# Will this change to a Trainium2 kernel pass its check?

The kernel runs 3 model parts in a row (dcn, ernie, nllbd) on the 8 cores of one Trainium2 chip. It is written with Tile and Bass and kept as a source tree under src/, which a build step joins into one file. The check builds it, runs it in the instruction-level simulator with the race detector on, and compares the outputs with a reference. The source before the change passes.

## The change

~~~diff
--- a/src/common/arena.py
+++ b/src/common/arena.py
@@ -1,7 +1,7 @@
 from dataclasses import dataclass
 from src.common.dims import BANK, BANKS, P, size_of
 ALIGN = 32
-MARGIN = 2.0
+MARGIN = 10.0
 OVERLAP = 4.0
 @dataclass(frozen=True)
 class Stage:
--- a/src/common/exchange.py
+++ b/src/common/exchange.py
@@ -51,7 +51,7 @@
             self._send_deferred()
             assert name in self.arrival or not self.kit.long_done, f"{name} is never sent"
             if name not in self.arrival:
-                yield 0.0, 1.0
+                yield 0.0, 1.0, 0.0
         yield from self.kit.clock.until(self.arrival[name], share)
     def swap_pairs(self, name: str, pieces: list) -> None:
         out, sem = self.landings[name], self.sem[name]
--- a/src/common/kit.py
+++ b/src/common/kit.py
@@ -19,6 +19,7 @@
         self.rank = self.tc.nc.sync.partition_id()
         self.parity = self.rank % 2
         self.parity_dve = self.tc.nc.vector.partition_id() % 2
+        self.fill = None
         self.net = None
         self.vec = None
     def enter(self, stage: str) -> None:
--- a/src/common/mm.py
+++ b/src/common/mm.py
@@ -33,9 +33,9 @@
     tokens = ps.shape[0]
     pairs = [(ones[:1, :tokens], row) for row in rows] + [(lhsT(k), weight(k)) for k in range(k_tiles)]
     return accumulate(nc, ps, pairs)
-def scale_rows(kit, weight, k_tiles: int, gain: str) -> None:
+def scale_rows(kit, weight, k_tiles: int, gain: str, multiply) -> None:
     for k in range(k_tiles):
-        kit.nc.scalar.mul(out=weight[:, k, :], in_=weight[:, k, :], mul=kit.vec.col(gain, k))
+        multiply(weight[:, k, :], weight[:, k, :], kit.vec.col(gain, k))
 def warm(kit, microseconds: float) -> None:
     some, n = kit.sb("warm"), 256
     count = int(microseconds / busy(1, n))
--- a/src/common/weave.py
+++ b/src/common/weave.py
@@ -4,20 +4,32 @@
     def until(self, when: float, share: float = 0.0):
         yield 0.0, max(0.0, when - self.now), share
 REST = 2.5
-def weave(clock: Clock, long, fill, warm, at_end) -> None:
+LEAST = 1.8
+class Fill:
+    def __init__(self, clock: Clock, chain):
+        self.clock, self.chain, self.light, self.ready = clock, chain, False, 0.0
+    def spend(self, budget: float, end: float, only_light: bool) -> None:
+        while budget > 0.0 and self.ready < max(end, self.clock.now + 0.1) and not (only_light and not self.light):
+            self.clock.now = max(self.clock.now, self.ready)
+            unit = next(self.chain, None)
+            if unit is None:
+                return
+            busy, gap, *network = unit
+            if network:
+                self.ready = self.clock.now + gap
+            else:
+                budget -= busy + gap
+                self.clock.now += busy + gap
+def weave(clock: Clock, long, fill: Fill, warm, at_end) -> None:
     for busy, gap, *share in long:
         clock.now += busy
-        end, left = clock.now + gap, share[0] if share else 0.0
-        while left > 0.0:
-            unit = next(fill, None)
-            if unit is None:
-                break
-            left -= unit[0] + unit[1]
-            clock.now += unit[0] + unit[1]
+        end = clock.now + gap
+        if share:
+            fill.spend(share[0], end, False)
+        elif gap >= LEAST:
+            fill.spend(gap, end, True)
         warm(end - clock.now - REST)
         clock.now = max(clock.now, end)
     at_end()
-    for busy, gap, *_ in fill:
-        clock.now += busy + gap
-        warm(gap - REST)
+    fill.spend(1e9, 1e9, False)
 
--- a/src/ernie/attention.py
+++ b/src/ernie/attention.py
@@ -45,10 +45,10 @@
     for j, first in [*units, (None, None)]:
         if j is not None:
             probs = probabilities(j, first)
-            yield busy(group * (j + 2), P), 1.8 if c.fills else 0.4
+            yield busy(group * (j + 2), P), 1.0 if c.fills else 0.4
         if before:
             turned(*before)
-            yield busy(group * (before[0] + 1), P), 0.6 if c.fills else 0.2
+            yield busy(group * (before[0] + 1), P), 0.4 if c.fills else 0.2
         if to_mix is not None:
             mixed(to_mix)
             yield busy(to_mix + 1, 2 * P), 0.0
--- a/src/plan.py
+++ b/src/plan.py
@@ -7,14 +7,14 @@
 LONG = [
     ("dcn.in", 0, 8), ("dcn.c0", 8, 13), ("dcn.d1", 12, 22), ("dcn.c1", 21, 27), ("dcn.d2", 26, 36),
     ("dcn.d3", 35, 40), ("dcn.c2", 39, 52), ("ernie.norm", 51, 63), ("ernie.qkv.a", 60, 69),
-    ("ernie.attn.a", 66, 82), ("ernie.o.a", 79, 100), ("ernie.up.a", 97, 107), ("ernie.down.a", 104, 124),
-    ("ernie.out.a", 121, 126), ("nllbd.in", 123, 138), ("nllbd.qkv", 135, 139), ("nllbd.attn", 136, 150),
-    ("nllbd.o", 147, 155), ("nllbd.cq", 152, 161), ("nllbd.cattn", 158, 171), ("nllbd.co", 168, 175),
-    ("nllbd.up", 172, 191), ("nllbd.down", 188, 193), ("nllbd.out", 190, 235), ("end", 232, 235),
+    ("ernie.attn.a", 66, 82), ("ernie.o.a", 79, 98), ("ernie.up.a", 96, 106), ("ernie.down.a", 103, 125),
+    ("ernie.out.a", 122, 127), ("nllbd.in", 124, 138), ("nllbd.qkv", 135, 140), ("nllbd.attn", 137, 150),
+    ("nllbd.o", 147, 155), ("nllbd.cq", 152, 161), ("nllbd.cattn", 158, 169), ("nllbd.co", 166, 174),
+    ("nllbd.up", 171, 187), ("nllbd.down", 184, 189), ("nllbd.out", 186, 217), ("end", 214, 217),
 ]
 FILL = [
-    ("ernie.qkv.b", 69, 90), ("ernie.attn.b", 87, 144), ("nllbd.mem", 140, 165), ("ernie.o.b", 162, 201),
-    ("ernie.up.b", 198, 216), ("ernie.down.b", 213, 232), ("ernie.out.b", 229, 235), ("end.fill", 232, 235),
+    ("ernie.qkv.b", 69, 90), ("ernie.attn.b", 87, 120), ("nllbd.mem", 117, 143), ("ernie.o.b", 140, 180),
+    ("ernie.up.b", 178, 197), ("ernie.down.b", 194, 213), ("ernie.out.b", 210, 217), ("end.fill", 214, 217),
 ]
 STAGES = [Stage(*s) for s in LONG] + [Stage(*s, fills=True) for s in FILL]
 FIRST, LAST = "dcn.in", "end"
--- a/src/schedule.py
+++ b/src/schedule.py
@@ -3,7 +3,7 @@
 from src.common.kit import Kit
 from src.common.mm import scale_rows, warm
 from src.common.vectors import Vectors
-from src.common.weave import weave
+from src.common.weave import Fill, weave
 from src.dcn import cross, deep, tail
 from src.dcn import enter as dcn_enter
 from src.ernie import attention, mlp, oproj, qkv, rope
@@ -23,7 +23,8 @@
         landings |= {name: outputs.landing(kit, name, blocks) for name, blocks in OUTPUTS.items()}
         with exchange.opened(kit, landings) as kit.net:
             dcn(kit)
-            weave(kit.clock, long_chain(kit), filling_chain(kit), lambda us: warm(kit, us), kit.end_long)
+            kit.fill = Fill(kit.clock, filling_chain(kit))
+            weave(kit.clock, long_chain(kit), kit.fill, lambda us: warm(kit, us), kit.end_long)
             print("CLOCK", [(n, round(t, 1)) for n, t in kit.log], "end", round(kit.clock.now, 1))
         kit.enter("end")
 def dcn(kit) -> None:
@@ -58,7 +59,7 @@
     yield from stage("ernie.norm", ernie_enter.run(kit, kit.ring(0, 4)))
     kit.vec.turn("ernie.cols", kit.ring(6, 1))
     for name in ("wk", "wq", "wv"):
-        scale_rows(kit, kit.sb(f"ernie.{name}"), 8, "ernie_g_a")
+        scale_rows(kit, kit.sb(f"ernie.{name}"), 8, "ernie_g_a", kit.nc.scalar.mul)
     rope.tables(kit, kit.ring(2, 2))
     kit.vec.turn("nllbd.turned", kit.ring(7, 1))
     yield 2.0, 0.0
@@ -67,19 +68,19 @@
     yield from stage("ernie.qkv.a", qkv.run(kit, kit.ring(4, 4), A))
     yield from stage("ernie.attn.a", attention.attend(kit, A, kit.ring(4, 2), kit.ring(6, 1), kit.ring(7, 1)))
     y0.send(1)
-    yield from landed("ernie.mix.in.a", 9.0)
+    yield from landed("ernie.mix.in.a", 9.5)
     kit.net.window(8.0)
     yield from stage("ernie.o.a", oproj.run(kit, high, A))
     y0.send(2)
     for name in ("wg", "wu"):
-        scale_rows(kit, kit.sb(f"ernie.{name}"), 8, "ernie_g_m")
+        scale_rows(kit, kit.sb(f"ernie.{name}"), 8, "ernie_g_m", kit.nc.vector.tensor_scalar_mul)
     kit.vec.cast("nllbd.direct")
-    yield from landed("ernie.h2T.all.a", 9.0)
+    yield from landed("ernie.h2T.all.a", 9.5)
     kit.net.window(12.0)
     yield from stage("ernie.up.a", mlp.up(kit, high, A))
     yield from stage("ernie.down.a", mlp.down(kit, high, A))
     y0.own()
-    yield from landed("ernie.part.in.a", 12.0)
+    yield from landed("ernie.part.in.a", 16.0)
     yield from stage("ernie.out.a", ernie_leave.run(kit, high, A))
     yield from stage("nllbd.in", nllbd_enter.run(kit))
     y0.send(2)
@@ -90,7 +91,7 @@
     yield from stage("nllbd.qkv", narrow.qkv(kit, high))
     yield from stage("nllbd.attn", attend.own(kit, high))
     y0.send(2)
-    yield from landed("nllbd.mix.own", 7.0)
+    yield from landed("nllbd.mix.own", 6.0)
     kit.net.window(18.0)
     yield from stage("nllbd.o", residual.run(kit, high, "o", kit.sb("nllbd.in")))
     yield from stage("nllbd.cq", narrow.norm(kit, high, kit.sb("nllbd.x"), "c"))
@@ -98,7 +99,7 @@
     yield from stage("nllbd.cattn", attend.cross(kit, high))
     y0.send(1)
     y1.send(1)
-    yield from landed("nllbd.mix.cross", 5.0)
+    yield from landed("nllbd.mix.cross", 4.0)
     kit.net.window(14.0)
     yield from stage("nllbd.co", residual.run(kit, high, "co", kit.sb("nllbd.x")))
     yield from stage("nllbd.up", narrow.norm(kit, high, kit.sb("nllbd.x"), "m"))
@@ -106,26 +107,29 @@
     y0.finish()
     y1.own()
     y1.finish()
-    yield from landed("nllbd.hid.all", 9.0)
+    yield from landed("nllbd.hid.all", 6.0)
     kit.net.window(99.0)
     yield from stage("nllbd.down", nllbd_mlp.down(kit, high))
     yield from stage("nllbd.out", nllbd_leave.send(kit))
-    yield from landed("nllbd.last.all", 8.0)
+    yield from landed("nllbd.last.all", 6.0)
     nllbd_leave.finish(kit)
 def filling_chain(kit):
     low, most, landed = kit.ring(0, 4), kit.ring(0, 5), kit.net.landed
-    def stage(name: str, chain):
+    def stage(name: str, chain, light: bool = False):
+        kit.fill.light = light
+        yield 0.0, 0.0
         kit.enter(name)
         yield from chain
     yield from landed("ernie.hT.all.b")
     yield from stage("ernie.qkv.b", qkv.run(kit, low, B))
     yield from stage("ernie.attn.b", attention.attend(kit, B, kit.ring(0, 4), kit.ring(4, 1), kit.ring(5, 1)))
-    yield from stage("nllbd.mem", memory.run(kit, low))
+    yield from stage("nllbd.mem", memory.run(kit, low), light=True)
     yield from landed("ernie.mix.in.b")
     yield from stage("ernie.o.b", oproj.run(kit, most, B))
+    kit.fill.light = True
     yield from landed("ernie.h2T.all.b")
-    yield from stage("ernie.up.b", mlp.up(kit, most, B))
-    yield from stage("ernie.down.b", mlp.down(kit, most, B))
+    yield from stage("ernie.up.b", mlp.up(kit, most, B), light=True)
+    yield from stage("ernie.down.b", mlp.down(kit, most, B), light=True)
     yield from landed("ernie.part.in.b")
     yield from stage("ernie.out.b", ernie_leave.run(kit, most, B))
     kit.enter("end.fill")
~~~

## Review

The change sets MARGIN from 2.0 to 10.0 in src/common/arena.py, beside an OVERLAP of 4.0. How do the arena's lines use MARGIN, OVERLAP and the stage times to place tiles?

~~~text
$ cat -n src/common/arena.py | sed -n '1,80p'
1	from dataclasses import dataclass
2	from src.common.dims import BANK, BANKS, P, size_of
3	ALIGN = 32
4	MARGIN = 2.0
5	OVERLAP = 4.0
6	@dataclass(frozen=True)
7	class Stage:
8	    name: str
9	    start: float
10	    end: float
11	    fills: bool = False
12	@dataclass(frozen=True)
13	class Slot:
14	    name: str
15	    shape: tuple
16	    dtype: object
17	    born: str
18	    dies: str
19	    copies: int = 1
20	    @property
21	    def stride(self) -> int:
22	        n = size_of(self.dtype)
23	        for d in self.shape[1:]:
24	            n *= d
25	        return -(-n // ALIGN) * ALIGN
26	    @property
27	    def nbytes(self) -> int:
28	        return self.stride * self.copies
29	def place(slots: list[Slot], stages: list[Stage]) -> tuple[dict[str, int], int]:
30	    at = {s.name: (i, s) for i, s in enumerate(stages)}
31	    life = {}
32	    for s in slots:
33	        (a, born), (b, dies) = at[s.born], at[s.dies]
34	        assert s.name not in life and born.start <= dies.end, s.name
35	        life[s.name] = (a, born, b, dies)
36	    def before(x, y) -> bool:
37	        (_, _, end, dies), (start, born, _, _) = x, y
38	        if dies.fills == born.fills:
39	            return end < start and dies.end <= born.start + OVERLAP
40	        return dies.end + MARGIN <= born.start
41	    def apart(x, y) -> bool:
42	        return before(x, y) or before(y, x)
43	    done: list[tuple[int, int, tuple]] = []
44	    offsets = {}
45	    for slot in sorted(slots, key=lambda s: (-s.nbytes, life[s.name][0], life[s.name][2])):
46	        mine = life[slot.name]
47	        busy = sorted((lo, hi) for lo, hi, other in done if not apart(mine, other))
48	        start = 0
49	        for lo, hi in busy:
50	            if start + slot.nbytes <= lo:
51	                break
52	            start = max(start, hi)
53	        offsets[slot.name] = start
54	        done.append((start, start + slot.nbytes, mine))
55	    return offsets, max(hi for _, hi, _ in done)
56	class Ring:
57	    def __init__(self, arena: "Arena", first: int, count: int):
58	        assert first + count <= BANKS
59	        self.arena, self.first, self.count, self.turn = arena, first, count, 0
60	    def next(self, shape, dtype, name: str = "ps"):
61	        nbytes = size_of(dtype)
62	        for d in shape[1:]:
63	            nbytes *= d
64	        wide = -(-nbytes // BANK)
65	        if self.turn % self.count + wide > self.count:
66	            self.turn = 0
67	        bank = self.first + self.turn % self.count
68	        self.turn = (self.turn + wide) % self.count
69	        return self.arena.bank(bank, shape, dtype, name)
70	class Arena:
71	    def __init__(self, sbuf, psum, slots: list[Slot], stages: list[Stage], limit: int):
72	        self.sbuf, self.psum = sbuf, psum
73	        self.slots = {s.name: s for s in slots}
74	        self.offsets, self.total = place(slots, stages)
75	        assert self.total <= limit, f"the plan takes {self.total} bytes of a partition, {limit} are there"
76	        self.tiles: dict[tuple[str, int], object] = {}
77	    def sb(self, name: str, copy: int = 0):
78	        slot = self.slots[name]
79	        copy %= slot.copies
80	        if (name, copy) not in self.tiles:
~~~

The change rewrites some stage windows in src/plan.py, which the arena presumably takes as input. Which stages and loads does src/plan.py list?

~~~text
$ cat -n src/plan.py | sed -n '1,80p'
1	from dataclasses import replace
2	from src.common import consts
3	from src.common.arena import Stage
4	from src.dcn import plan as dcn
5	from src.ernie import plan as ernie
6	from src.nllbd import plan as nllbd
7	LONG = [
8	    ("dcn.in", 0, 8), ("dcn.c0", 8, 13), ("dcn.d1", 12, 22), ("dcn.c1", 21, 27), ("dcn.d2", 26, 36),
9	    ("dcn.d3", 35, 40), ("dcn.c2", 39, 52), ("ernie.norm", 51, 63), ("ernie.qkv.a", 60, 69),
10	    ("ernie.attn.a", 66, 82), ("ernie.o.a", 79, 100), ("ernie.up.a", 97, 107), ("ernie.down.a", 104, 124),
11	    ("ernie.out.a", 121, 126), ("nllbd.in", 123, 138), ("nllbd.qkv", 135, 139), ("nllbd.attn", 136, 150),
12	    ("nllbd.o", 147, 155), ("nllbd.cq", 152, 161), ("nllbd.cattn", 158, 171), ("nllbd.co", 168, 175),
13	    ("nllbd.up", 172, 191), ("nllbd.down", 188, 193), ("nllbd.out", 190, 235), ("end", 232, 235),
14	]
15	FILL = [
16	    ("ernie.qkv.b", 69, 90), ("ernie.attn.b", 87, 144), ("nllbd.mem", 140, 165), ("ernie.o.b", 162, 201),
17	    ("ernie.up.b", 198, 216), ("ernie.down.b", 213, 232), ("ernie.out.b", 229, 235), ("end.fill", 232, 235),
18	]
19	STAGES = [Stage(*s) for s in LONG] + [Stage(*s, fills=True) for s in FILL]
20	FIRST, LAST = "dcn.in", "end"
21	GROUPS = [*dcn.GROUPS, *ernie.GROUPS, *nllbd.GROUPS]
22	LANDING = "dcn.in"
23	LANDINGS = [s.name for s in (*dcn.landings(LANDING), *ernie.landings(LANDING), *nllbd.landings(LANDING))]
24	def slots():
25	    shared = [*consts.slots(FIRST, LAST, "ernie.qkv.b"), *(slot for group in GROUPS for slot in group.slots())]
26	    return shared + dcn.slots() + dcn.landings(LANDING) + ernie.slots() + ernie.landings(LANDING) + nllbd.slots() + nllbd.landings(LANDING)
27	def loads():
28	    d, e, n = dcn.loads(), ernie.loads(), nllbd.loads()
29	    held = lambda event, *groups: [replace(load, after=event) for group in groups for load in group]
30	    return [
31	        *d["c0"], *d["cols"],
32	        *held("dcn.x", d["d1"][:1]), *d["d1"][1:], *d["c1"], *d["d2"], *d["d3"], *d["rows"], *d["c2"],
33	        *e["cols"], *e["rope"], *e["heads"], *n["vectors"][:1], *e["out"][:2],
34	        *held("ernie.hT.a", e["out"][2:], n["vectors"][1:]),
35	        *held("ernie.mix.a", e["up"]),
36	        *held("ernie.h2T.a", e["down"], n["memory"], n["narrow"]),
37	        *held("nllbd.in", n["own"], n["mlp"][:1]),
38	        *held("nllbd.mix.own", n["cross"], n["mlp"][1:]),
39	    ]
~~~

The lines of src/plan.py showed loads and stages. In which order does src/schedule.py emit the long chain, and which psum rings does it use?

~~~text
$ cat -n src/schedule.py | sed -n '1,80p'
1	from src import plan
2	from src.common import consts, exchange, outputs
3	from src.common.kit import Kit
4	from src.common.mm import scale_rows, warm
5	from src.common.vectors import Vectors
6	from src.common.weave import weave
7	from src.dcn import cross, deep, tail
8	from src.dcn import enter as dcn_enter
9	from src.ernie import attention, mlp, oproj, qkv, rope
10	from src.ernie import enter as ernie_enter
11	from src.ernie import leave as ernie_leave
12	from src.ernie.config import A, B
13	from src.nllbd import attend, memory, narrow, residual
14	from src.nllbd import enter as nllbd_enter
15	from src.nllbd import leave as nllbd_leave
16	from src.nllbd import mlp as nllbd_mlp
17	OUTPUTS = {"out0": 8, "out1.a": A.count} | {f"out1.b{j}": 1 for j in range(B.count)}
18	def run(tc, ins, outs) -> None:
19	    with tc.sbuf_pool(name="sbuf", bufs=1) as sbuf, tc.psum_pool(name="psum", bufs=1) as psum, tc.manual_schedule():
20	        kit = Kit(tc, ins, outs, sbuf, psum, plan.STAGES, plan.slots(), plan.loads())
21	        kit.vec = Vectors(kit, plan.GROUPS)
22	        landings = {name: kit.sb(name)[:] for name in plan.LANDINGS}
23	        landings |= {name: outputs.landing(kit, name, blocks) for name, blocks in OUTPUTS.items()}
24	        with exchange.opened(kit, landings) as kit.net:
25	            dcn(kit)
26	            weave(kit.clock, long_chain(kit), filling_chain(kit), lambda us: warm(kit, us), kit.end_long)
27	            print("CLOCK", [(n, round(t, 1)) for n, t in kit.log], "end", round(kit.clock.now, 1))
28	        kit.enter("end")
29	def dcn(kit) -> None:
30	    consts.make(kit)
31	    dcn_enter.load(kit)
32	    kit.enter("dcn.in")
33	    warm(kit, 5.0)
34	    dcn_enter.turned(kit, kit.ring(1, 4))
35	    warm(kit, 1.0)
36	    kit.vec.turn("dcn.cols", kit.ring(1, 1))
37	    kit.enter("dcn.c0")
38	    cross.run(kit, 0, kit.ring(0, 2))
39	    kit.enter("dcn.d1")
40	    deep.first(kit, kit.ring(2, 4))
41	    kit.enter("dcn.c1")
42	    cross.run(kit, 1, kit.ring(0, 2))
43	    kit.enter("dcn.d2")
44	    deep.second(kit, kit.ring(2, 2))
45	    kit.enter("dcn.d3")
46	    sums = deep.last(kit, kit.ring(4, 4))
47	    kit.enter("dcn.c2")
48	    tail.cross(kit, kit.ring(0, 4))
49	    tail.norm(kit)
50	    tail.finish(kit, sums)
51	def long_chain(kit):
52	    high, landed = kit.ring(6, 2), kit.net.landed
53	    y0 = outputs.Output(kit, "out0", 0, 0, OUTPUTS["out0"], kit.sb("dcn.y")[:])
54	    y1 = outputs.Output(kit, "out1.a", 1, A.cols.start, A.count, kit.sb("ernie.y.a")[:])
55	    def stage(name: str, chain):
56	        kit.enter(name)
57	        yield from chain
58	    yield from stage("ernie.norm", ernie_enter.run(kit, kit.ring(0, 4)))
59	    kit.vec.turn("ernie.cols", kit.ring(6, 1))
60	    for name in ("wk", "wq", "wv"):
61	        scale_rows(kit, kit.sb(f"ernie.{name}"), 8, "ernie_g_a")
62	    rope.tables(kit, kit.ring(2, 2))
63	    kit.vec.turn("nllbd.turned", kit.ring(7, 1))
64	    yield 2.0, 0.0
65	    yield from landed("ernie.hT.all.a")
66	    kit.net.window(12.0)
67	    yield from stage("ernie.qkv.a", qkv.run(kit, kit.ring(4, 4), A))
68	    yield from stage("ernie.attn.a", attention.attend(kit, A, kit.ring(4, 2), kit.ring(6, 1), kit.ring(7, 1)))
69	    y0.send(1)
70	    yield from landed("ernie.mix.in.a", 9.0)
71	    kit.net.window(8.0)
72	    yield from stage("ernie.o.a", oproj.run(kit, high, A))
73	    y0.send(2)
74	    for name in ("wg", "wu"):
75	        scale_rows(kit, kit.sb(f"ernie.{name}"), 8, "ernie_g_m")
76	    kit.vec.cast("nllbd.direct")
77	    yield from landed("ernie.h2T.all.a", 9.0)
78	    kit.net.window(12.0)
79	    yield from stage("ernie.up.a", mlp.up(kit, high, A))
80	    yield from stage("ernie.down.a", mlp.down(kit, high, A))
~~~

Which semaphore and clock rules does src/common/exchange.py use, and what does landed yield to the weave?

~~~text
$ cat -n src/common/exchange.py | sed -n '1,77p'
1	from contextlib import contextmanager
2	from concourse import mybir
3	from concourse.libnrt import get_dma_mask_from_physical
4	from concourse.replica_groups import PhysicalAddress, logical_to_physical_core_id
5	from src.common.dims import CORES, GROUPS
6	POOL = mybir.EngineType.Pool
7	FIXED, RATE = 3.0, 0.15e6
8	ALL_ENGINES = 16
9	def address(arm, rank: int):
10	    logical = arm.logical - arm.logical % CORES + rank
11	    return PhysicalAddress.from_phys(logical_to_physical_core_id(logical, arm.node_id_4), node_id=arm.node_id_4)
12	def target(arm, rank: int) -> dict:
13	    pa = address(arm, rank)
14	    return {"pid": pa.pnc, "routing_id": pa.rid, "dma_engine_mask": get_dma_mask_from_physical(arm.pa.phys, pa.phys)}
15	def incoming(arm, rank: int) -> int:
16	    return get_dma_mask_from_physical(address(arm, rank).phys, arm.pa.phys).bit_count()
17	class Exchange:
18	    def __init__(self, kit, cc, landings: dict):
19	        self.kit, self.cc, self.landings = kit, cc, landings
20	        self.sem = dict(zip(landings, cc.sems, strict=True))
21	        self.arrival: dict[str, float] = {}
22	        self.rings_free, self.window_end = 0.0, 0.0
23	        self.deferred: list = []
24	    def window(self, microseconds: float) -> None:
25	        self.window_end = self.kit.clock.now + microseconds
26	        self._send_deferred()
27	    def _fits(self, name: str) -> bool:
28	        start = max(self.kit.clock.now, self.rings_free)
29	        return self.kit.long_done or start + self.landings[name].nbytes() / RATE < self.window_end
30	    def _send_deferred(self) -> None:
31	        while self.deferred and self._fits(self.deferred[0][0]):
32	            name, src, form = self.deferred.pop(0)
33	            self._broadcast(name, src, False, **form)
34	    def _broadcast(self, name: str, src, fill: bool, **form) -> None:
35	        if fill:
36	            self.deferred.append((name, src, form))
37	            self._send_deferred()
38	            return
39	        out, sem = self.landings[name], self.sem[name]
40	        inc = self.cc.remote_dma_broadcast_einops(out, src, remote_sem=sem, **form)
41	        self.cc.wait_inc(sem, inc, acquire=[out])
42	        start = max(self.kit.clock.now, self.rings_free)
43	        self.rings_free = start + out.nbytes() / RATE
44	        self.arrival[name] = self.rings_free + FIXED
45	    def gather(self, name: str, src, pattern: str, sizes=None, fill: bool = False) -> None:
46	        self._broadcast(name, src, fill, repeat=pattern, sizes=sizes)
47	    def scatter(self, name: str, src, pattern: str, sizes=None, fill: bool = False) -> None:
48	        self._broadcast(name, src, fill, rearrange=pattern, sizes=sizes)
49	    def landed(self, name: str, share: float = 0.0):
50	        while name not in self.arrival:
51	            self._send_deferred()
52	            assert name in self.arrival or not self.kit.long_done, f"{name} is never sent"
53	            if name not in self.arrival:
54	                yield 0.0, 1.0
55	        yield from self.kit.clock.until(self.arrival[name], share)
56	    def swap_pairs(self, name: str, pieces: list) -> None:
57	        out, sem = self.landings[name], self.sem[name]
58	        for arm in self.kit.tc.SwitchCoreId([POOL]):
59	            for piece, src in pieces:
60	                self.cc.remote_dma(piece(out), src, remote_sem=sem, **target(arm, arm.logical % CORES ^ 1))
61	        self.cc.wait_inc(sem, ALL_ENGINES * len(pieces), acquire=[out])
62	    def to_first(self, name: str, piece, src) -> None:
63	        out, sem = self.landings[name], self.sem[name]
64	        for arm in self.kit.tc.SwitchCoreId([POOL]):
65	            rank = arm.logical % CORES
66	            if rank:
67	                self.cc.remote_dma(piece(out, rank), src, remote_sem=sem, **target(arm, 0))
68	        self.rings_free = max(self.kit.clock.now, self.rings_free) + (CORES - 1) * src.nbytes() / RATE
69	    def end_first(self, name: str, pieces: int) -> None:
70	        out, sem = self.landings[name], self.sem[name]
71	        for arm in self.kit.tc.SwitchCoreId([POOL]):
72	            if arm.logical % CORES == 0:
73	                self.cc.wait_inc(sem, pieces * sum(incoming(arm, r) for r in range(1, CORES)), acquire=[out])
74	@contextmanager
75	def opened(kit, landings: dict):
76	    with kit.tc.collective(replica_groups=GROUPS, shared_outs=list(landings.values()), sems=len(landings)) as cc:
77	        yield Exchange(kit, cc, landings)
~~~

Which tiles does src/ernie/plan.py place, from which stage to which stage, and with what shapes?

~~~text
$ cat -n src/ernie/plan.py | sed -n '1,76p'
1	from src.common.arena import Slot
2	from src.common.dims import BF16, CORES, D, F32, HALF, KD, P
3	from src.common.stream import blocks
4	from src.common.vectors import Group
5	from src.ernie import rope
6	from src.ernie.config import A, ALL_HEADS, B, BLOCKS, HEADS, HIDDEN, MINE, TOKENS
7	GROUPS = [Group("ernie.cols", "turned", {"ernie_g_a": D, "ernie_g_m": D}, "dcn.in", "ernie.norm", "ernie.o.a")]
8	KH = HIDDEN // P
9	def chunk_slots(c) -> list[Slot]:
10	    at = lambda name: f"ernie.{name}.{c.name}"
11	    return [
12	        Slot(at("hT"), (P, KD, c.share), BF16, "ernie.norm", "ernie.norm"),
13	        Slot(at("raw"), (P, c.tokens), BF16, at("qkv"), at("qkv"), copies=3),
14	        Slot(at("rope"), (P, c.tokens), BF16, at("qkv"), at("qkv"), copies=4),
15	        Slot(at("vT"), (P, c.tokens), BF16, at("qkv"), at("qkv")),
16	        Slot(at("p"), (P, 1, TOKENS) if c.fills else (P, HEADS, c.tokens), BF16, at("attn"), at("attn"), copies=4 if c.fills else 2),
17	        Slot(at("pT"), (P, c.first + c.count, HEADS, P), BF16, at("attn"), at("attn"), copies=2),
18	        Slot(at("sm"), (P, 3, HEADS), F32, at("attn"), at("attn"), copies=4),
19	        Slot(at("mix"), (P, CORES, HEADS, c.share), BF16, at("attn"), at("attn")),
20	        Slot(at("x1T"), (P, KD, c.share), F32, at("o"), at("out")),
21	        Slot(at("sq"), (P, KD, c.share), BF16, at("o"), at("o")),
22	        Slot(at("ms"), (c.share, 1), F32, at("o"), at("o")),
23	        Slot(at("diag"), (c.share, c.share), F32, at("o"), at("o")),
24	        Slot(at("rstd"), (P, c.share), F32, at("o"), at("o")),
25	        Slot(at("h2T"), (P, KD, c.share), BF16, at("o"), at("o")),
26	        Slot(at("th"), (P, c.tokens), F32, at("up"), at("up"), copies=2),
27	        Slot(at("act"), (P, c.tokens), F32, at("up"), at("up"), copies=2),
28	        Slot(at("hidT"), (P, KH, c.tokens), BF16, at("up"), at("down")),
29	        Slot(at("part"), (P, CORES, KD, c.share), BF16, at("down"), at("down")),
30	        Slot(at("yT"), (P, KD, c.share), BF16, at("out"), at("out")),
31	        Slot(at("y"), (c.share, D), BF16, at("out"), "end" if c is A else "end.fill"),
32	    ]
33	def landings(born: str) -> list[Slot]:
34	    out = []
35	    for c in (A, B):
36	        at = lambda name: f"ernie.{name}.{c.name}"
37	        out += [
38	            Slot(at("hT.all"), (P, CORES, KD, c.share), BF16, born, at("qkv")),
39	            Slot(at("mix.in"), (P, CORES, HEADS, c.share), BF16, born, at("o")),
40	            Slot(at("h2T.all"), (P, CORES, KD, c.share), BF16, born, at("up")),
41	            Slot(at("part.in"), (P, CORES, KD, c.share), BF16, born, at("out")),
42	        ]
43	    return out
44	def slots() -> list[Slot]:
45	    qkv, attn, last = "ernie.qkv.b", "ernie.attn.b", "ernie.down.b"
46	    return chunk_slots(A) + chunk_slots(B) + [
47	        Slot("ernie.wq", (P, KD, HEADS * P), BF16, "dcn.in", qkv),
48	        Slot("ernie.wk", (P, KD, P), BF16, "dcn.in", qkv),
49	        Slot("ernie.wv", (P, KD, P), BF16, "dcn.in", qkv),
50	        *(Slot(f"ernie.wo.{i}", (P, ALL_HEADS // 4, D), BF16, "dcn.c2" if i < 2 else "ernie.norm", "ernie.o.b") for i in range(4)),
51	        Slot("ernie.wg", (P, KD, HIDDEN), BF16, "dcn.c2", "ernie.up.b"),
52	        Slot("ernie.wu", (P, KD, HIDDEN), BF16, "dcn.c2", "ernie.up.b"),
53	        Slot("ernie.wd", (P, KH, D), BF16, "dcn.c2", last),
54	        Slot("ernie.cs", (P, 2, BLOCKS, 64), BF16, "dcn.in", "ernie.norm"),
55	        Slot("ernie.cs2", (P, 2, BLOCKS, 64, 2), BF16, "ernie.norm", "ernie.norm"),
56	        Slot("ernie.cosT", (P, TOKENS), BF16, "ernie.norm", qkv),
57	        Slot("ernie.sinT", (P, TOKENS), BF16, "ernie.norm", qkv),
58	        Slot("ernie.y0T", (P, KD, MINE), BF16, "ernie.norm", "ernie.o.b"),
59	        Slot("ernie.junk", (P, HALF), BF16, "dcn.c2", "dcn.c2"),
60	        Slot("ernie.ss", (P, 2), F32, "dcn.c2", "ernie.norm"),
61	        Slot("ernie.diag", (P, MINE), F32, "ernie.norm", "ernie.norm"),
62	        Slot("ernie.rstd", (P, MINE), F32, "ernie.norm", "ernie.norm"),
63	        Slot("ernie.qT", (P, HEADS, TOKENS), BF16, "ernie.qkv.a", attn),
64	        Slot("ernie.kT", (P, TOKENS), BF16, "ernie.qkv.a", attn),
65	        Slot("ernie.v", (P, BLOCKS, P), BF16, "ernie.qkv.a", attn),
66	    ]
67	def loads():
68	    heads = [blocks("ernie.wq", "ernie_w_q", KD, 0, HEADS * P), blocks("ernie.wk", "ernie_w_k", KD, 0, P), blocks("ernie.wv", "ernie_w_v", KD, 0, P)]
69	    return {
70	        "cols": [g.load() for g in GROUPS],
71	        "rope": [rope.load()],
72	        "heads": heads,
73	        "out": [blocks(f"ernie.wo.{i}", "ernie_w_o", ALL_HEADS // 4, 0, D, row=i * 4 * P) for i in range(4)],
74	        "up": [blocks("ernie.wg", "ernie_w_gate", KD, 0, HIDDEN), blocks("ernie.wu", "ernie_w_up", KD, 0, HIDDEN)],
75	        "down": [blocks("ernie.wd", "ernie_w_down", KH, 0, D)],
76	    }
~~~

Which tiles does src/nllbd/plan.py place, from which stage to which stage, and with what shapes?

~~~text
$ cat -n src/nllbd/plan.py | sed -n '1,63p'
1	from src.common.arena import Slot
2	from src.common.dims import BF16, CORES, D, F32, KD, P
3	from src.common.stream import blocks, runs, whole
4	from src.common.vectors import Group
5	from src.nllbd.config import ALL_HIDDEN, HEADS, HIDDEN, MEM_BLOCKS, MEMORY, TOKENS
6	GROUPS = [
7	    Group("nllbd.turned", "turned", {f"nllbd_b_{n}": P for n in ("q", "k", "cq", "ck")}, "dcn.in", "ernie.norm", "nllbd.cq"),
8	    Group(
9	        "nllbd.direct", "direct", {**{f"nllbd_{v}_{n}": D for n in "acm" for v in "gb"}, "nllbd_b_up": HIDDEN}, "ernie.qkv.a", "ernie.up.a", "nllbd.up"
10	    ),
11	    Group("nllbd.rows", "row", {"nllbd_b_cv": P, "nllbd_b_v": P, "nllbd_b_o": D, "nllbd_b_co": D, "nllbd_b_down": P}, "ernie.qkv.a", "", "nllbd.down"),
12	]
13	KH = HIDDEN // P
14	def slots() -> list[Slot]:
15	    narrow = {"wq": "qkv", "wk": "qkv", "wv": "qkv", "wcq": "cq", "wck": "mem", "wcv": "mem"}
16	    return [Slot(f"nllbd.{n}", (P, KD, P), BF16, "ernie.o.a" if last != "mem" else "ernie.up.a", f"nllbd.{last}") for n, last in narrow.items()] + [
17	        Slot("nllbd.wo", (P, KD, D), BF16, "nllbd.in", "nllbd.o"),
18	        Slot("nllbd.wco", (P, KD, D), BF16, "nllbd.o", "nllbd.co"),
19	        Slot("nllbd.wup", (P, KD, HIDDEN), BF16, "nllbd.in", "nllbd.up"),
20	        Slot("nllbd.wd", (P, CORES, KH, P), BF16, "nllbd.o", "nllbd.down"),
21	        Slot("nllbd.mem", (P, MEM_BLOCKS, D), BF16, "ernie.up.a", "nllbd.mem"),
22	        Slot("nllbd.memT", (P, KD, MEMORY), BF16, "nllbd.mem", "nllbd.mem"),
23	        Slot("nllbd.ckT", (P, MEMORY), BF16, "nllbd.mem", "nllbd.cattn"),
24	        Slot("nllbd.cv", (P, MEM_BLOCKS, P), BF16, "nllbd.mem", "nllbd.cattn"),
25	        Slot("nllbd.x", (TOKENS, D), F32, "nllbd.o", "nllbd.out"),
26	        Slot("nllbd.stat", (TOKENS, 2, 6), F32, "nllbd.in", "nllbd.up"),
27	        Slot("nllbd.mv", (TOKENS, 2), F32, "nllbd.in", "nllbd.up"),
28	        Slot("nllbd.rstd", (TOKENS, 1), F32, "nllbd.in", "nllbd.up"),
29	        Slot("nllbd.h", (TOKENS, D), BF16, "nllbd.in", "nllbd.up"),
30	        Slot("nllbd.hT", (P, KD, TOKENS), BF16, "nllbd.in", "nllbd.up"),
31	        Slot("nllbd.qT", (P, TOKENS), BF16, "nllbd.qkv", "nllbd.cattn"),
32	        Slot("nllbd.kT", (P, TOKENS), BF16, "nllbd.qkv", "nllbd.attn"),
33	        Slot("nllbd.v", (TOKENS, P), BF16, "nllbd.qkv", "nllbd.attn"),
34	        Slot("nllbd.p", (TOKENS, HEADS, MEMORY), BF16, "nllbd.attn", "nllbd.cattn"),
35	        Slot("nllbd.pT", (P, HEADS, MEM_BLOCKS, TOKENS), BF16, "nllbd.attn", "nllbd.cattn"),
36	        Slot("nllbd.sm", (TOKENS, 3, HEADS), F32, "nllbd.attn", "nllbd.cattn"),
37	        Slot("nllbd.mix", (P, TOKENS), BF16, "nllbd.attn", "nllbd.cattn"),
38	        Slot("nllbd.hidT", (P, KH, TOKENS), BF16, "nllbd.up", "nllbd.up"),
39	        Slot("nllbd.last", (TOKENS, P), BF16, "nllbd.down", "nllbd.out"),
40	        Slot("nllbd.y", (TOKENS, D), BF16, "nllbd.out", "nllbd.out"),
41	    ]
42	def landings(born: str) -> list[Slot]:
43	    return [
44	        Slot("nllbd.in", (P, D), BF16, born, "nllbd.o"),
45	        Slot("nllbd.mix.own", (P, CORES, TOKENS), BF16, born, "nllbd.o"),
46	        Slot("nllbd.mix.cross", (P, CORES, TOKENS), BF16, born, "nllbd.co"),
47	        Slot("nllbd.hid.all", (P, CORES, KH, TOKENS), BF16, born, "nllbd.down"),
48	        Slot("nllbd.last.all", (TOKENS, CORES, P), BF16, born, "nllbd.out"),
49	    ]
50	def loads():
51	    wd = lambda kit: kit.ins["nllbd_w_down"].rearrange("(r p c) n -> p r c n", p=P, c=KH)
52	    mem = lambda kit: kit.ins["nllbd_mem"].rearrange("(b p) d -> p b d", p=P)
53	    assert ALL_HIDDEN == CORES * HIDDEN
54	    memory = [runs("nllbd.wck", "nllbd_w_ck"), runs("nllbd.wcv", "nllbd_w_cv"), whole("nllbd.mem", mem)]
55	    narrow = [runs(f"nllbd.w{n}", f"nllbd_w_{n}") for n in ("q", "k", "v", "cq")]
56	    return {
57	        "vectors": [g.load() for g in GROUPS],
58	        "memory": memory,
59	        "narrow": narrow,
60	        "own": [blocks("nllbd.wo", "nllbd_w_o", KD, 0, D)],
61	        "cross": [blocks("nllbd.wco", "nllbd_w_co", KD, 0, D)],
62	        "mlp": [runs("nllbd.wup", "nllbd_w_up"), whole("nllbd.wd", wd)],
63	    }
~~~

The plans give lifetimes by stage name: nllbd.ckT and nllbd.cv run from nllbd.mem, a filling stage, to nllbd.cattn, a long stage. What in src/schedule.py lines 80 to 135 orders nllbd.cattn after nllbd.mem, and which stage follows which?

~~~text
$ cat -n src/schedule.py | sed -n '80,135p'
80	    yield from stage("ernie.down.a", mlp.down(kit, high, A))
81	    y0.own()
82	    yield from landed("ernie.part.in.a", 12.0)
83	    yield from stage("ernie.out.a", ernie_leave.run(kit, high, A))
84	    yield from stage("nllbd.in", nllbd_enter.run(kit))
85	    y0.send(2)
86	    yield from landed("nllbd.in", 3.0)
87	    kit.net.window(13.0)
88	    yield 0.0, 1.5
89	    yield from narrow.norm(kit, high, kit.sb("nllbd.in"), "a")
90	    yield from stage("nllbd.qkv", narrow.qkv(kit, high))
91	    yield from stage("nllbd.attn", attend.own(kit, high))
92	    y0.send(2)
93	    yield from landed("nllbd.mix.own", 7.0)
94	    kit.net.window(18.0)
95	    yield from stage("nllbd.o", residual.run(kit, high, "o", kit.sb("nllbd.in")))
96	    yield from stage("nllbd.cq", narrow.norm(kit, high, kit.sb("nllbd.x"), "c"))
97	    yield from narrow.cross_q(kit, high)
98	    yield from stage("nllbd.cattn", attend.cross(kit, high))
99	    y0.send(1)
100	    y1.send(1)
101	    yield from landed("nllbd.mix.cross", 5.0)
102	    kit.net.window(14.0)
103	    yield from stage("nllbd.co", residual.run(kit, high, "co", kit.sb("nllbd.x")))
104	    yield from stage("nllbd.up", narrow.norm(kit, high, kit.sb("nllbd.x"), "m"))
105	    yield from nllbd_mlp.up(kit, high)
106	    y0.finish()
107	    y1.own()
108	    y1.finish()
109	    yield from landed("nllbd.hid.all", 9.0)
110	    kit.net.window(99.0)
111	    yield from stage("nllbd.down", nllbd_mlp.down(kit, high))
112	    yield from stage("nllbd.out", nllbd_leave.send(kit))
113	    yield from landed("nllbd.last.all", 8.0)
114	    nllbd_leave.finish(kit)
115	def filling_chain(kit):
116	    low, most, landed = kit.ring(0, 4), kit.ring(0, 5), kit.net.landed
117	    def stage(name: str, chain):
118	        kit.enter(name)
119	        yield from chain
120	    yield from landed("ernie.hT.all.b")
121	    yield from stage("ernie.qkv.b", qkv.run(kit, low, B))
122	    yield from stage("ernie.attn.b", attention.attend(kit, B, kit.ring(0, 4), kit.ring(4, 1), kit.ring(5, 1)))
123	    yield from stage("nllbd.mem", memory.run(kit, low))
124	    yield from landed("ernie.mix.in.b")
125	    yield from stage("ernie.o.b", oproj.run(kit, most, B))
126	    yield from landed("ernie.h2T.all.b")
127	    yield from stage("ernie.up.b", mlp.up(kit, most, B))
128	    yield from stage("ernie.down.b", mlp.down(kit, most, B))
129	    yield from landed("ernie.part.in.b")
130	    yield from stage("ernie.out.b", ernie_leave.run(kit, most, B))
131	    kit.enter("end.fill")
132	    last = [outputs.Output(kit, f"out1.b{j}", 1, B.cols.start + 128 * j, 1, kit.sb("ernie.y.b")[16 * j : 16 * j + 16, :]) for j in range(B.count)]
133	    for do in (outputs.Output.send, outputs.Output.own, outputs.Output.finish):
134	        for part in last:
135	            do(part)
~~~

In src/common/exchange.py line 40 sends, line 41 calls wait_inc with acquire=[out], and lines 35 and 36 put the sends of fills into deferred. What do the loads of src/common/stream.py wait for before a tile is overwritten: the entered stage alone or an instruction?

~~~text
$ cat -n src/common/stream.py | sed -n '1,52p'
1	from dataclasses import dataclass
2	from concourse import mybir
3	from src.common.dims import spans
4	RING = 12
5	PACKET = 1 << 18
6	@dataclass(frozen=True)
7	class Load:
8	    slot: str
9	    parts: tuple
10	    after: str = ""
11	class Stream:
12	    def __init__(self, kit, loads: list[Load]):
13	        self.kit, self.waiting, self.count = kit, list(loads), 0
14	        self.sems = [kit.tc.alloc_semaphore(f"stream{i}") for i in range(RING)]
15	        self.seen: dict[str, object] = {}
16	    def pump(self) -> None:
17	        kit = self.kit
18	        while self.waiting:
19	            load = self.waiting[0]
20	            if not kit.born(load.slot) or (load.after and load.after not in self.seen):
21	                return
22	            self.waiting.pop(0)
23	            self.issue(load)
24	    def issue(self, load: Load) -> None:
25	        kit, tile, sem = self.kit, self.kit.sb(load.slot), self.sems[self.count % RING]
26	        self.count += 1
27	        parts = [(part(tile), source(kit)) for part, source in load.parts]
28	        parts = [piece for out, src in parts for piece in packets(out, src)]
29	        with kit.tc.tile_critical(name=load.slot.replace(".", "_"), done={(sem, 16 * len(parts)): [tile]}):
30	            for out, src in parts:
31	                kit.nc.sync.dma_start(out=out, in_=src).then_inc(sem, 16)
32	            section = kit.tc.active_crit_inst
33	        if load.after and self.seen[load.after]:
34	            sync = mybir.DependencyInfo(mybir.DependencyClass.Sync, mybir.DependencyReason.DATA)
35	            kit.tc.add_manual_dep(section, self.seen[load.after], sync, reason="load held back for an exchange")
36	    def event(self, name: str, inst=None) -> None:
37	        self.seen[name] = inst.ins.name if inst is not None else ""
38	        self.pump()
39	def packets(out, src) -> list:
40	    if out.shape[0] != 128 or len(out.shape) < 3:
41	        return [(out, src)]
42	    step = max(1, PACKET * out.shape[1] // out.nbytes())
43	    return [(out[:, a : a + n], src[:, a : a + n]) for a, n in spans(out.shape[1], step)]
44	def whole(slot: str, source, after: str = "") -> Load:
45	    return Load(slot, ((lambda tile: tile[:], source),), after)
46	def blocks(slot: str, name: str, k_tiles: int, first: int, width: int, row: int = 0) -> Load:
47	    def source(kit):
48	        rows = kit.ins[name][row : row + k_tiles * 128, first : first + width]
49	        return rows.rearrange("(k p) n -> p k n", p=128)
50	    return whole(slot, source)
51	def runs(slot: str, name: str) -> Load:
52	    return whole(slot, lambda kit: kit.ins[name].rearrange("(p k) n -> p k n", p=128))
~~~

Nothing in src/schedule.py lines 80 to 98 shows a wait for nllbd.mem before nllbd.cattn. Lines 20 to 23 of src/common/stream.py hold loads until the slot's stage is entered and, for a held load, its event is seen. Sizes in the plans depend on constants such as c.share, c.tokens, HIDDEN and KD that no printed line has valued. What are the numeric constants of the configs?

~~~text
$ grep -rnE '^(P|D|KD|HALF|CORES|BANKS?|OWN|WHO|TOKENS|HIDDEN|HEADS|ALL_HIDDEN|MEMORY|MEM_BLOCKS|WARM|[A-Z][A-Z_0-9, ]*) = [^\[({]*$' src
src/ernie/config.py:2:BLOCKS = 6
src/ernie/config.py:3:SHARE = 16
src/ernie/config.py:4:MINE = BLOCKS * SHARE
src/ernie/config.py:5:TOKENS = 128 * BLOCKS
src/ernie/config.py:6:HEADS = 2
src/ernie/config.py:7:DIM = 128
src/ernie/config.py:8:ALL_HEADS = 16
src/ernie/config.py:9:HIDDEN = 384
src/ernie/config.py:10:EPS = 1e-6
src/ernie/config.py:11:SCALE = 0.088388348
src/ernie/mlp.py:5:KH = HIDDEN // P
src/ernie/plan.py:8:KH = HIDDEN // P
src/nllbd/config.py:1:TOKENS = 96
src/nllbd/config.py:2:MEMORY = 384
src/nllbd/config.py:3:MEM_BLOCKS = 3
src/nllbd/config.py:4:HEADS = 2
src/nllbd/config.py:5:DIM = 64
src/nllbd/config.py:6:HIDDEN = 512
src/nllbd/config.py:7:ALL_HIDDEN = 4096
src/nllbd/config.py:8:EPS = 1e-5
src/nllbd/config.py:9:SCALE = 0.125
src/nllbd/config.py:10:PAIRS = 2
src/nllbd/mlp.py:4:KH = HIDDEN // P
src/nllbd/plan.py:13:KH = HIDDEN // P
src/dcn/config.py:1:TOKENS = 128
src/dcn/config.py:2:SHARE = 16
src/dcn/config.py:3:BLOCKS = 8
src/dcn/config.py:4:HIDDEN = 1024
src/dcn/config.py:5:OWN = 512
src/dcn/config.py:6:WHO = 2
src/dcn/config.py:7:EPS = 1e-5
src/dcn/plan.py:7:KO, KH = OWN // P, HIDDEN // P
src/common/mm.py:2:CYCLE = 1 / 1950
src/common/mm.py:3:LEAST = 0.026
src/common/mm.py:4:WARM_BANK = 5
src/common/kit.py:4:SBUF_LIMIT = 207 * 1024
src/common/outputs.py:3:SP = mybir.EngineType.SP
src/common/outputs.py:4:SHARE = 16
src/common/arena.py:3:ALIGN = 32
src/common/arena.py:4:MARGIN = 2.0
(61 lines in all)
~~~

The change shortens the gaps that src/ernie/attention.py declares for the filling chain, without other edits there. Which tiles and units does the attention use?

~~~text
$ cat -n src/ernie/attention.py | sed -n '1,60p'
1	from src.common.dims import BF16, CORES, F32, HALF, P, spans
2	from src.common.mm import busy, turn
3	from src.common.softmax import normalise
4	from src.ernie.config import HEADS, SHARE
5	def scores(kit, ps, head: int, j: int) -> None:
6	    nc, width = kit.nc, (j + 1) * P
7	    q, kT = kit.sb("ernie.qT")[:, head, j * P : (j + 1) * P], kit.sb("ernie.kT")
8	    for a, n in spans(width, HALF):
9	        last = a + n == width
10	        if last:
11	            n -= P
12	        if n:
13	            nc.tensor.matmul(ps[:, a : a + n], lhsT=q, rhs=kT[:, a : a + n], start=True, stop=True)
14	        if last:
15	            nc.tensor.matmul(ps[:, j * P : width], lhsT=q, rhs=kT[:, j * P : width], start=True, stop=False)
16	            nc.tensor.matmul(ps[:, j * P : width], lhsT=kit.sb("ident")[:], rhs=kit.sb("mask")[:], start=False, stop=True)
17	def attend(kit, c, for_scores, for_turns, for_mix):
18	    nc, v, mix = kit.nc, kit.sb("ernie.v"), kit.sb(f"ernie.mix.{c.name}")
19	    group = 1 if c.fills else HEADS
20	    def probabilities(j: int, first: int):
21	        at, width = ((j - c.first) * HEADS + first) // group, (j + 1) * P
22	        ps = for_scores.next((P, group, width), F32)
23	        for h in range(group):
24	            scores(kit, ps[:, h, :], first + h, j)
25	        probs = kit.sb(f"ernie.p.{c.name}", at)[:, :, :width]
26	        normalise(kit, ps[:], probs, kit.sb(f"ernie.sm.{c.name}", at))
27	        return probs
28	    def turned(j: int, first: int, probs) -> None:
29	        back = for_turns.next((P, group, j + 1, P), BF16)
30	        for h in range(group):
31	            for i in range(j + 1):
32	                turn(kit, back[:, h, i, :], probs[:, h, i * P : (i + 1) * P], P)
33	        copy = nc.vector.tensor_copy if first else nc.scalar.copy
34	        out = kit.sb(f"ernie.pT.{c.name}", j)[:, : j + 1, first : first + group, :]
35	        copy(out=out.rearrange("p i h t -> p h i t"), in_=back[:])
36	    def mixed(j: int) -> None:
37	        pT, own = kit.sb(f"ernie.pT.{c.name}", j), j - c.first
38	        ps = for_mix.next((P, HEADS, P), F32)
39	        for i in range(j + 1):
40	            nc.tensor.matmul(ps[:], lhsT=v[:, i, :], rhs=pT[:, i, :, :], start=i == 0, stop=i == j)
41	        out = mix[:, :, :, own * SHARE : (own + 1) * SHARE].rearrange("p s h q -> p h s q")
42	        nc.vector.tensor_copy(out=out, in_=ps[:].rearrange("p h (s q) -> p h s q", s=CORES))
43	    units = [(j, first) for j in range(c.first, c.first + c.count) for first in range(0, HEADS, group)]
44	    before, to_mix = None, None
45	    for j, first in [*units, (None, None)]:
46	        if j is not None:
47	            probs = probabilities(j, first)
48	            yield busy(group * (j + 2), P), 1.8 if c.fills else 0.4
49	        if before:
50	            turned(*before)
51	            yield busy(group * (before[0] + 1), P), 0.6 if c.fills else 0.2
52	        if to_mix is not None:
53	            mixed(to_mix)
54	            yield busy(to_mix + 1, 2 * P), 0.0
55	        to_mix = before[0] if before and before[1] + group == HEADS else None
56	        before = (j, first, probs) if j is not None else None
57	    yield 0.0, 0.4
58	    mixed(to_mix)
59	    kit.net.scatter(f"ernie.mix.in.{c.name}", mix[:], "R p S h t -> S p R h t", fill=c.fills)
60	    yield busy(to_mix + 1, 2 * P), 0.0
~~~

nllbd.mem becomes a light fill stage that may run inside long stages. Which units, tiles and gaps does src/nllbd/memory.py give to the clock?

~~~text
$ cat -n src/nllbd/memory.py | sed -n '1,23p'
1	from src.common.dims import ALU, BF16, F32, KD, P
2	from src.common.mm import accumulate, busy, turn
3	from src.nllbd.config import MEM_BLOCKS, MEMORY
4	def run(kit, ring):
5	    nc, mem, memT = kit.nc, kit.sb("nllbd.mem"), kit.sb("nllbd.memT")
6	    for b in range(MEM_BLOCKS):
7	        apart = mem[:, b, :].rearrange("t (p k) -> t k p", k=KD)
8	        ps = ring.next((P, KD, P), BF16)
9	        for k in range(KD):
10	            turn(kit, ps[:, k, :], apart[:, k, :], P)
11	        copy = nc.vector.tensor_copy if b % 2 else nc.scalar.copy
12	        copy(out=memT[:, :, b * P : (b + 1) * P], in_=ps[:])
13	        yield busy(KD, P), 0.0
14	    ps = ring.next((P, MEMORY), F32)
15	    accumulate(nc, ps[:], [(kit.sb("nllbd.wck")[:, k, :], memT[:, k, :]) for k in range(KD)])
16	    nc.vector.tensor_scalar(out=kit.sb("nllbd.ckT")[:], in0=ps[:], scalar1=kit.vec.col("nllbd_b_ck", 0), scalar2=None, op0=ALU.add)
17	    yield busy(KD, MEMORY), 0.0
18	    ps = ring.next((P, MEM_BLOCKS, P), F32)
19	    for b in range(MEM_BLOCKS):
20	        pairs = [(kit.sb("ones")[:1, :], kit.vec.row("nllbd_b_cv", 0, P))]
21	        accumulate(nc, ps[:, b, :], pairs + [(memT[:, k, b * P : (b + 1) * P], kit.sb("nllbd.wcv")[:, k, :]) for k in range(KD)])
22	    nc.scalar.copy(out=kit.sb("nllbd.cv")[:], in_=ps[:])
23	    yield busy(MEM_BLOCKS * (KD + 1), P), 0.0
~~~

nllbd.ckT and nllbd.cv live from nllbd.mem to nllbd.cattn by src/nllbd/plan.py lines 23 and 24. Where does src/nllbd/attend.py read them, and which gaps does it yield that the filling chain may now use?

~~~text
$ cat -n src/nllbd/attend.py | sed -n '1,33p'
1	from src.common.dims import BF16, F32, HALF, P
2	from src.common.mm import busy, turn
3	from src.common.softmax import normalise
4	from src.nllbd.config import DIM, HEADS, MEM_BLOCKS, TOKENS
5	def heads(kit, ring, keys, values, sizes: list[int], landing: str):
6	    nc, width, causal, blocks = kit.nc, sum(sizes), landing == "nllbd.mix.own", range(len(sizes))
7	    channels = [slice(head * DIM, (head + 1) * DIM) for head in range(HEADS)]
8	    probs, pT = kit.sb("nllbd.p")[:, :, :width], kit.sb("nllbd.pT")
9	    both = ring.next((TOKENS, HEADS, HALF), F32)
10	    for head, ch in enumerate(channels):
11	        ps = both[:, head, :width]
12	        nc.tensor.matmul(ps, lhsT=kit.sb("nllbd.qT")[ch, :], rhs=keys[ch, :], start=True, stop=not causal)
13	        if causal:
14	            nc.tensor.matmul(ps, lhsT=kit.sb("ident")[:TOKENS, :TOKENS], rhs=kit.sb("mask")[:TOKENS, :TOKENS], start=False, stop=True)
15	    normalise(kit, both[:, :, :width], probs, kit.sb("nllbd.sm"))
16	    yield busy(2, width), 2.6
17	    back = ring.next((P, HEADS, len(sizes), TOKENS), BF16)
18	    for head in range(HEADS):
19	        for i in blocks:
20	            turn(kit, back[: sizes[i], head, i, :], probs[:, head, i * P : i * P + sizes[i]], TOKENS)
21	    nc.vector.tensor_copy(out=pT[: sizes[0], :, : len(sizes), :], in_=back[: sizes[0]])
22	    yield busy(2 * len(sizes), TOKENS), 0.6
23	    mix = ring.next((P, TOKENS), F32)
24	    for head, ch in enumerate(channels):
25	        for i in blocks:
26	            nc.tensor.matmul(mix[ch, :], lhsT=values(i)[:, ch], rhs=pT[: sizes[i], head, i, :], start=i == 0, stop=i == blocks[-1])
27	    nc.vector.tensor_copy(out=kit.sb("nllbd.mix")[:], in_=mix[:])
28	    kit.net.gather(landing, kit.sb("nllbd.mix")[:], "R p t -> S p R t")
29	    yield busy(2 * len(sizes), TOKENS), 0.0
30	def own(kit, ring):
31	    return heads(kit, ring, kit.sb("nllbd.kT"), lambda i: kit.sb("nllbd.v"), [TOKENS], "nllbd.mix.own")
32	def cross(kit, ring):
33	    return heads(kit, ring, kit.sb("nllbd.ckT"), lambda i: kit.sb("nllbd.cv")[:, i, :], [P] * MEM_BLOCKS, "nllbd.mix.cross")
~~~

By the stage times, first fit sets ernie.mix.b at 96256 to 98304, clear of nllbd.memT at 129024 to 135168, likely. The deferred ernie.mix.b send and nllbd.mem weigh most; first fit likely keeps their bytes apart. Slots under 2048 bytes, the consts and Tile's rule for overlapping tiles were not worked through and stay open. Does the changed kernel pass the check?

## Verdict

1. The change alters stage times, MARGIN, shares and the weave: light fills (nllbd.mem, ernie.up.b, ernie.down.b) may enter long gaps of at least 1.8.
2. Order of chains: before, arena.py line 40 let chains share bytes after 2.0; now 10.0 is required. nllbd.mem follows attn.b in the filling chain and likely starts in the ernie.part.in.a share, after ernie.up.a has released its loads, and ends before nllbd.cattn reads ckT and cv.
3. Heaviest risk: ernie.mix.b dies with attn.b, but its send may wait for the window of nllbd.in while nllbd.mem writes. First fit gives mix.b 96256 to 98304, where nllbd.wd comes only from nllbd.o, and memT 129024 to 135168. ckT and cv outlive nllbd.o's start, so they cannot lie under wd. It does not fire.
4. PSUM: the long chain then uses banks 6 and 7, fills 0 to 5 (schedule.py lines 52, 116 and 122).
5. Waiting: after the long chain, long_done lets deferred sends go (exchange.py line 29), so spend ends.
6. Open: slots under 2048 bytes and consts; weighed as small.

Forecast: passes.

## The check

~~~text
tile_stack_dcn_ernie_nllbd.py: 40 modules, 1482 lines
Relative error of output 0 in the simulator: 3.303e-03
Relative error of output 1 in the simulator: 4.630e-03
Relative error of output 2 in the simulator: 5.717e-03
1 passed
~~~

## What the pass rests on

The verdict run showed that the kernel passes, with relative errors of 3.303e-03, 4.630e-03 and 5.717e-03, though it shows no reason. No line read holds a wait that puts nllbd.mem before nllbd.cattn; the weave's emission order does it. Does the kernel fail when nllbd.mem is emitted after nllbd.cattn has sent nllbd.mix.cross?

The weave must emit nllbd.mem, which writes nllbd.ckT and nllbd.cv, before nllbd.cattn, which reads both in heads of src/nllbd/attend.py. With the filling chain held until nllbd.mix.cross is sent, the attention comes first in emission order, so Tile has no earlier write to make it wait for. Its score matmul should then read bytes of nllbd.ckT that nllbd.mem has not written through that tensor. Order within the filling chain stays the same.

~~~diff
--- a/src/schedule.py
+++ b/src/schedule.py
@@ -123,6 +123,7 @@
     yield from landed("ernie.hT.all.b")
     yield from stage("ernie.qkv.b", qkv.run(kit, low, B))
     yield from stage("ernie.attn.b", attention.attend(kit, B, kit.ring(0, 4), kit.ring(4, 1), kit.ring(5, 1)))
+    yield from landed("nllbd.mix.cross")
     yield from stage("nllbd.mem", memory.run(kit, low), light=True)
     yield from landed("ernie.mix.in.b")
     yield from stage("ernie.o.b", oproj.run(kit, most, B))
~~~

Bad read: the build likely succeeds, and the simulator stops at a matmul of nllbd.cattn on the tensor engine that reads nllbd_ckT_0, reported as uninitialized or potentially conflicting with an older tensor.

~~~text
tile_stack_dcn_ernie_nllbd.py: 40 modules, 1483 lines
E   concourse.bass_interp.WorkerFailure: Worker process crashed during simulation: 1 (exit code 1), 2 (exit code 1), 3 (exit code 1), 4 (exit code 1), 5 (exit code 1), 6 (exit code 1), 7 (exit code 1), 8 (exit code 1)
E   Worker 1 raised RuntimeError: Attempt to read data for sbuf tensor nllbd_ckT_0_7980 (id: 164) accessed memory that's potentially conflicting with
E     - ernie_wv_0_1422 (debug: Some(OpDebugInfo(OpDebugInfoData { op_name: None, tensorizer_id: None, filename: Some("tile_stack_dcn_ernie_nllbd.py"), lineno: Some(105), bass_funcname: Some("common_arena__Arena.sb"), kernel_name: Some("test_tile_stack_dcn_ernie_nllbd:timed_kernel"), 
E    [len(self.mem_ids) = 183]
E   caused by RuntimeError: in instruction I-7982: OpDebugInfo(OpDebugInfoData { op_name: None, tensorizer_id: None, filename: Some("tile_stack_dcn_ernie_nllbd.py"), lineno: Some(1198), bass_funcname: Some("nllbd_attend__heads"), kernel_name: Some("test_tile_stack_dcn_ernie_nllbd:timed_kernel"), 
E   (The other workers' errors are in this exception's `raised`, and on stderr.)
1 failed
~~~

## Why

nllbd.mem, in the filling chain, writes nllbd.ckT and nllbd.cv; nllbd.cattn, in the long chain, reads both in heads of src/nllbd/attend.py, which then sends nllbd.mix.cross. The changed kernel passed. With landed("nllbd.mix.cross") put before nllbd.mem in src/schedule.py, that stage is emitted only after those reads, and the run failed: a read of nllbd_ckT_0 in heads met bytes potentially conflicting with ernie_wv_0. This bears out that the pass depends on nllbd.mem being emitted before that attention. The runs do not isolate MARGIN, the stage times, the light fills, the scaling on the vector engine or the deferred send of ernie.mix.b. In these runs the kernel failed with the writer of nllbd.ckT held behind its reader's send, and passed without that hold.

Read before the verdict: src/common/arena.py:1-80, src/plan.py:1-80, src/schedule.py:1-80, src/common/exchange.py:1-77, src/ernie/plan.py:1-76, src/nllbd/plan.py:1-63, src/schedule.py:80-135, src/common/stream.py:1-52, src/ernie/attention.py:1-60, src/nllbd/memory.py:1-23, src/nllbd/attend.py:1-33.
